# Will this change to a Trainium2 kernel pass its check?

The kernel runs 3 model parts in a row (amd135, samvit, qwen05) on the 8 cores of one Trainium2 chip. It is written with Tile and Bass and kept as a source tree under src/, which a build step joins into one file. The check builds it, runs it in the instruction-level simulator with the race detector on, and compares the outputs with a reference. The source before the change passes.

## The change

~~~diff
--- a/src/amd135/attend.py
+++ b/src/amd135/attend.py
@@ -1,11 +1,12 @@
-from src.amd135 import columns, scores
+from src.amd135 import columns, gather, scores
 from src.amd135.config import GROUPS, ORDER, WINDOWS
 from src.common import out, pe, softmax
+from src.common.kinds import ACT
 BEHIND = {(0, 0): [7], (0, 1): [8], (0, 2): [9], (0, 3): [10, 11], (1, 0): [12], (1, 1): [13], (1, 2): [14]}
 def unit(k, r, i):
     kind, j = ORDER[i]
     if kind == "E" and j % 2 == 0:
-        k.pe.wait_ge(k.s.kf[r][j // 2], 16)
+        k.pe.wait_ge(gather.arrived(k.s, r, j // 2), 16)
     {"E": scores.early, "L": scores.late, "T": scores.flip}[kind](k, r, j)
 def emit(k, r):
     s = k.s
@@ -38,4 +39,5 @@
     for g in range(GROUPS):
         for w in range(WINDOWS):
             softmax.weights(k, 12 * r + 4 * g + w, 128 - 32 * w, 32 if w == 1 else 0)
+    k.act.preload_act_table(ACT.Silu)
 
--- a/src/amd135/finish.py
+++ b/src/amd135/finish.py
@@ -1,7 +1,8 @@
+from src.amd135.config import LAYERS
 from src.common import exchange
 def hand_over(k, value):
     t, s = k.t, k.s
-    k.pool.wait_ge(s.x, value)
-    exchange.wait_credits(k, s.crd, 1)
+    k.pool.wait_ge(s.xb, value)
+    exchange.wait_credits(k, s.crd, LAYERS)
     exchange.scatter_rows(k, t.xs[:], t.xb[:], s.xa, s.lxa)
 
--- a/src/amd135/gather.py
+++ b/src/amd135/gather.py
@@ -4,14 +4,16 @@
 from src.common.kinds import BF, P
 def buffers(k):
     shared = lambda name, shape: k.nc.dram_tensor(name, shape, BF, addr_space="Shared")
-    k.keys_all = [[shared(f"keys{r}{g}", [P, 8, 256]) for g in range(PIECES)] for r in range(LAYERS)]
+    k.keys_all = [{g: shared(f"keys{r}{g}", [P, 8, 256]) for g in range(1, PIECES)} for r in range(LAYERS)]
     k.values_all = [shared(f"values{r}", [P, 8, 780]) for r in range(LAYERS)]
 def keys_and_values(k, r):
     t, s = k.t, k.s
+    if r:
+        exchange.wait_credits(k, s.crd, r)
     for g in range(PIECES):
         k.pool.wait_ge(s.kt, 3 * r + g + 1)
         piece = t.kT[:, 2 * g : 2 * g + 2].rearrange("p c n -> p (c n)")
-        exchange.gather(k, k.keys_all[r][g][:, :, :], piece, s.ka[r][g], s.lk)
+        exchange.gather(k, k.keys_all[r][g][:, :, :] if g else t.kg[:, :, 0:256], piece, s.ka[r][g], s.lk)
     k.pool.wait_ge(s.va, r + 1)
     exchange.gather_rows(k, k.values_all[r][:, :, :], t.vA[:].rearrange("p h e -> p (h e)"), (s.vr0, s.vr1)[r], s.lv)
     in_order(k, r)
@@ -20,7 +22,7 @@
     if r:
         sp.wait_ge(s.pvd, 12 * r)
         sp.wait_ge(s.kl, 6 * r)
-    for g in range(PIECES):
+    for g in range(1, PIECES):
         sp.wait_ge(s.ka[r][g], exchange.SHARED)
         sp.dma_start(t.kg[:, :, 256 * g : 256 * g + 256], k.keys_all[r][g][:, :, :]).then_inc(s.kf[r][g], 16)
     sp.wait_ge((s.vr0, s.vr1)[r], exchange.SHARED)
@@ -30,11 +32,13 @@
     src = t.kg[:].rearrange("p r (h b i) -> p h b r i", h=PAIRS, b=8)
     for hp in range(PAIRS):
         if hp % 2 == 0:
-            k.pool.wait_ge(s.kf[r][hp // 2], 16)
+            k.pool.wait_ge(arrived(s, r, hp // 2), 16)
         out = t.kt[:, hp].rearrange("p (b r i) -> p b r i", b=8, r=8)
         k.pool.tensor_copy(out, src[:, hp]).then_inc(s.kl, 1)
-def release(k):
+def arrived(s, r, g):
+    return s.kf[r][g] if g else s.ka[r][0]
+def release(k, r):
     s = k.s
-    k.pool.wait_ge(s.pvd, 12 * LAYERS)
+    k.pool.wait_ge(s.pvd, 12 * r + 12)
     exchange.give_credits(k, s.crd, s.crl)
 
--- a/src/amd135/mlp.py
+++ b/src/amd135/mlp.py
@@ -61,6 +61,7 @@
             a.wait_ge(s.th, 4 * r + j)
             dst = t.hidT[:, 4 * j - 4 : 4 * j].rearrange("p c n -> p (c n)")
             a.copy(dst, t.bank16(6 + (j - 1) % 2)[:, 0:512]).then_inc(s.hT2, 1)
+    a.preload_act_table(ACT.Exp)
 def dve(k, r):
     t, s, v = k.t, k.s, k.dve
     for j in range(UNITS):
--- a/src/common/arena.py
+++ b/src/common/arena.py
@@ -54,7 +54,7 @@
     ("vp", [2, 780], BF, "@kt+3072"),
     ("kn", [4, 1024], BF, "@kg"),
     ("kpos", [4, 8, P], BF, "@vg"),
-    ("xq", [896], BF, "@kg+8192"),
+    ("xq", [768], BF, "@kg+8192"),
     ("pgh", [8, 14], BF, "@pT+6208"),
     ("pgx", [8, 14], F32, "@vg+8192"),
     ("pgt", [8, P], BF, "@kg+9984"),
@@ -81,6 +81,7 @@
     ("ph", [7, 2], BF, "@pT+2496"),
     ("px", [7, 2], F32, "@pT+2560"),
     ("pt", [P], BF, "@pT+5952"),
+    ("mx", [28], BF, "@pT+6464"),
     ("sq", [80], BF, "@pT+2624"),
     ("hq", [80], BF, "@pT+2816"),
     ("yp", [112], F32, "@pT+3008"),
--- a/src/common/consts.py
+++ b/src/common/consts.py
@@ -2,14 +2,13 @@
 from concourse import bass
 from src.common.kinds import ALU, BF, CORES, F32, NEG, P
 GAINS = [
-    ("samvit_g_a", 24, 6), ("samvit_b_a", 30, 6), ("samvit_g_m", 36, 6), ("samvit_b_m", 42, 6), ("qwen05_g_a", 60, 7),
-    ("qwen05_g_m", 67, 7),
+    ("samvit_g_a", 24, 6), ("samvit_b_a", 30, 6), ("samvit_g_m", 36, 6), ("samvit_b_m", 42, 6),
 ]
 CHUNKED = [
-    ("samvit_b_q", 48, 0, 6), ("samvit_b_k", 54, 6, 6), ("qwen05_b_q", 74, 12, 7), ("qwen05_b_k", 81, 19, 1),
-    ("qwen05_b_v", 82, 20, 1),
+    ("samvit_b_q", 48, 0, 6), ("samvit_b_k", 54, 6, 6), ("qwen05_g_a", 60, 12, 7), ("qwen05_g_m", 67, 19, 7),
+    ("qwen05_b_q", 74, 26, 7), ("qwen05_b_k", 81, 33, 1), ("qwen05_b_v", 82, 34, 1),
 ]
-TURNS, NROWS = 21, 23
+TURNS, NROWS = 35, 37
 NVEC = 85
 BROWS = [("samvit_b_v", 0, 1), ("samvit_b_o", 1, 1), ("samvit_b_up", 2, 2), ("samvit_b_down", 4, 1)]
 def token(i, core):
@@ -112,10 +111,8 @@
     k.pe.transpose(columns, t.vrow[0:NROWS, :], t.eye[0:NROWS, 0, 0:NROWS]).then_inc(s.lv2, 1)
     v.wait_ge(s.lv2, 1)
     v.tensor_scalar(t.vecs[:, 48:54], columns[:, 0:6], 0.125, None, ALU.mult)
-    v.tensor_copy(t.vecs[:, 54:60], columns[:, 6:12])
-    v.tensor_copy(t.vecs[:, 74:NVEC], columns[:, 12:NROWS]).then_inc(s.lv2, 1)
+    v.tensor_copy(t.vecs[:, 54:NVEC], columns[:, 6:NROWS]).then_inc(s.lv2, 1)
     v.tensor_copy(t.vecs[:, 24:48], t.gains[:, 24:48])
-    v.tensor_copy(t.vecs[:, 60:74], t.gains[:, 60:74])
     v.tensor_copy(t.turn[:], t.tabT[:].rearrange("p (n f) -> p n f", n=5))
     own = t.eye[:, 1, 0:2].unsqueeze(1).broadcast_to([P, 7, 2])
     v.tensor_scalar(t.mnew[:].rearrange("p (g b) -> p g b", b=2), own, -NEG, NEG, ALU.mult, ALU.add)
--- a/src/common/halves.py
+++ b/src/common/halves.py
@@ -15,11 +15,14 @@
     k.act.copy(t.po[:], t.pair(2)[:, 0:768]).then_inc(s.po, 1)
     k.pool.wait_ge(s.po, i + 1)
     sends.to_neighbour(k, [(t.pr[:], t.po[:], s.px, 16)], s.lpx)
-def residual(k, i, out):
+def residual(k, i, ready, more):
     t, s, v = k.t, k.s, k.dve
     v.wait_ge(s.px, 16 * i + 16)
     v.tensor_tensor(t.x[:], t.x[:], t.pr[:], ALU.add).then_inc(s.xr, 1)
     v.wait_ge(s.dn, 2 * i + 2)
     v.wait_ge(s.xr, i + 1)
-    v.tensor_tensor(out, t.x[:], t.pair(0)[:, 0:768], ALU.add).then_inc(s.x, 1)
+    v.tensor_tensor(t.xb[:], t.x[:], t.pair(0)[:, 0:768], ALU.add).then_inc(s.xb, 1)
+    if more:
+        v.wait_ge(s.xb, ready)
+        v.tensor_tensor(t.x[:], t.x[:], t.pair(0)[:, 0:768], ALU.add).then_inc(s.x, 1)
 
--- a/src/common/norm.py
+++ b/src/common/norm.py
@@ -1,14 +1,12 @@
 from src.common.kinds import ACT, ALU
 from src.common.pe import flips
-def rms(k, n, need, gains, eps):
+def rms(k, n, gains, eps):
     t, s = k.t, k.s
-    k.act.wait_ge(s.x, need)
+    k.act.wait_ge(s.xb, n)
     if n and n % 2 == 0:
         k.act.wait_ge(s.lpx, 8 * n)
-    k.act.activation(t.ra[:], t.x[:], ACT.Square, scale=768.0**-0.5, accum_out=t.stat[:, 0:1]).then_inc(s.ss, 1)
-    k.dve.wait_ge(s.x, need)
-    k.dve.tensor_copy(t.xb[:], t.x[:]).then_inc(s.xb, 1)
-    turn(k, n)
+    k.act.activation(t.ra[:], t.xb[:], ACT.Square, scale=768.0**-0.5, accum_out=t.stat[:, 0:1]).then_inc(s.ss, 1)
+    turn(k, n, n)
     for half in range(2):
         k.dve.wait_ge(s.tp, 2 * n + half + 1)
         src = t.bank16(6 + half)[:, 0:384].rearrange("p (c n) -> p c n", c=3)
@@ -20,9 +18,9 @@
     k.pool.tensor_scalar(t.stat[:, 2:3], t.stat[:, 0:1], eps, None, ALU.add).then_inc(s.st3, 1)
     k.pool.wait_ge(s.st3, n + 1)
     k.pool.tensor_tensor(t.stat[:, 1:2], t.stat[:, 2:3], t.stat[:, 15:16], ALU.pow).then_inc(s.rs, 1)
-def turn(k, n):
+def turn(k, n, ready):
     t, s = k.t, k.s
-    k.pe.wait_ge(s.xb, n + 1)
+    k.pe.wait_ge(s.xb, ready)
     for half in range(2):
         flips(k.pe, t.bank16(6 + half), t.xb, 3 * half, 3, t.eye[:, 0], 6).then_inc(s.tp, 1)
 def layer(k, n, i, need, rows, gain, bias, eps):
@@ -40,7 +38,7 @@
     k.pool.tensor_tensor(st[:, 15:16], st[:, 14:15], t.stat[:, 15:16], ALU.pow).then_inc(s.rs, 1)
     v.wait_ge(s.rs, n + 1)
     v.tensor_scalar(t.xb[:], rows[:], st[:, 12:13], st[:, 15:16], ALU.subtract, ALU.mult).then_inc(s.xb, 1)
-    turn(k, n)
+    turn(k, n, n + 1)
     for c in range(6):
         if c % 3 == 0:
             v.wait_ge(s.tp, 2 * n + c // 3 + 1)
--- a/src/common/out.py
+++ b/src/common/out.py
@@ -23,8 +23,11 @@
         last = wide(k.pe, t.pair(0), t.mixT[:, c], weight(c), c == 0 and bias is None, c == 5)
     if part:
         last.then_inc(s.o, 1)
-def residual(k, r):
+def residual(k, r, ready=0):
     t, s = k.t, k.s
     k.dve.wait_ge(s.o, r + 1)
+    if ready:
+        k.dve.tensor_tensor(t.xb[:], t.x[:], t.pair(0)[:, 0:768], ALU.add).then_inc(s.xb, 1)
+        k.dve.wait_ge(s.xb, ready)
     k.dve.tensor_tensor(t.x[:], t.x[:], t.pair(0)[:, 0:768], ALU.add).then_inc(s.x, 1)
 
--- a/src/common/sends.py
+++ b/src/common/sends.py
@@ -19,7 +19,5 @@
         if rank(arm) == 0:
             for target in range(CORES):
                 rows = src[4 * target : 4 * target + 4]
-                for i, part in enumerate((slice(0, 768), slice(0, 128))):
-                    out = dst[:, 768 * i : 768 * i + part.stop]
-                    k.pool.remote_dma(out, rows[:, part], remote_sem=arrived, local_sem=left, **route(arm, target, 1, i))
+                k.pool.remote_dma(dst, rows, remote_sem=arrived, local_sem=left, **route(arm, target, 1))
 
--- a/src/qwen05/begin.py
+++ b/src/qwen05/begin.py
@@ -1,10 +1,11 @@
 from src.qwen05.config import CHUNKS
 def emit(k):
     t, s = k.t, k.s
-    k.pe.wait_ge(s.hq, 2)
+    k.pe.wait_ge(s.hq, 1)
     out = t.bank(0)[:, 0:14].rearrange("p (c b) -> p c b", b=2)
     for c in range(CHUNKS):
-        last = k.pe.matmul(out[:, c], t.xq[0:4, c : c + 890 : 7], t.eye[0:4, 0, 1:4:2], start=True, stop=True)
+        at = 128 * (c % 6)
+        last = k.pe.matmul(out[:, c], t.xq[0:4, at : at + 128], t.eye[0:4, 0, 1:4:2], start=True, stop=True)
     last.then_inc(s.qp, 1)
     k.dve.wait_ge(s.qp, 1)
     k.dve.tensor_copy(t.qx[:], out).then_inc(s.qd, 1)
--- a/src/qwen05/finish.py
+++ b/src/qwen05/finish.py
@@ -6,16 +6,15 @@
     t, s, v = k.t, k.s, k.dve
     v.wait_ge(s.y2a, 64)
     v.tensor_reduce(t.ys[:], t.yq[:].rearrange("p r n -> p n r"), X, ALU.add).then_inc(s.qd, 1)
-    v.wait_ge(s.qd, 28)
+    v.wait_ge(s.qd, 29)
     v.wait_ge(s.pgb, 16)
     x = t.pgx[:].rearrange("p r (c b) -> p c r b", b=2)
     y = t.ys[:].rearrange("p (c r b) -> p c r b", c=CHUNKS, b=2)
     v.tensor_tensor(t.yb[:].rearrange("p c (r b) -> p c r b", b=2), y, x, ALU.add).then_inc(s.qd, 1)
-    k.pe.wait_ge(s.qd, 29)
+    k.pe.wait_ge(s.qd, 30)
     for c in range(CHUNKS):
         last = k.pe.transpose(t.bank16(7)[0:16, 128 * c : 128 * c + 128], t.yb[:, c], t.eye[:, 0])
     last.then_inc(s.qp, 1)
-    v.wait_ge(s.qp, 15)
-    src = t.bank16(7)[0:16, 0:896].rearrange("t (c p) -> t p c", c=CHUNKS)
-    v.tensor_copy(t.yo[0:16, :].rearrange("t (p c) -> t p c", c=CHUNKS), src).then_inc(s.qd, 1)
+    v.wait_ge(s.qp, 16)
+    v.tensor_copy(t.yo[0:16, :], t.bank16(7)[0:16, 0:896]).then_inc(s.qd, 1)
 
--- a/src/qwen05/mix.py
+++ b/src/qwen05/mix.py
@@ -9,7 +9,12 @@
     pe.wait_ge(s.qa, 2)
     pe.wait_ge(s.ld[n % 10], 32 * (n // 10 + 1))
     w = t.qw[:].rearrange("p a (k j g) -> p a k j g", k=4, j=8)
-    sums, mixes = t.bank(0)[0:64, 0:28], t.bank(7)[0:64, 0:28]
+    for bk in range(4):
+        for jp in range(8):
+            lhsT = row(k, *cache(bk, 2 * jp), 128)
+            out = t.bank(3)[:, 14 * bk : 14 * bk + 14].rearrange("p (a g) -> p a g", a=2)
+            add(pe, out, lhsT, w[:, :, bk, jp], start=bk == 0 and jp == 0, stop=bk == 3 and jp == 7)
+    sums, fresh = t.bank(0)[0:64, 0:28], t.bank(7)[0:64, 0:28]
     for a in range(2):
         for jp in range(8):
             out = sums.rearrange("p (k g) -> p k g", k=4)
@@ -18,17 +23,22 @@
         new = t.qwn[0:2, kv].rearrange("p (g b) -> p b g", b=2)
         for_head = lambda ap: ap.rearrange("p (b k g) -> p k b g", b=2, k=2)[:, kv]
         add(pe, for_head(sums), t.ones[0:2, 0:64], new, stop=kv == 1)
-        add(pe, for_head(mixes), t.vt[0:2, 64 * kv : 64 * kv + 64], new, start=kv == 0)
-    for bk in range(4):
-        for j in range(16):
-            lhsT = row(k, *cache(bk, j), 64)
-            last = add(pe, mixes[:, 7 * bk : 7 * bk + 7], lhsT, w[:, j % 2, bk, j // 2], stop=bk == 3 and j == 15)
+        last = add(pe, for_head(fresh), t.vt[0:2, 64 * kv : 64 * kv + 64], new, start=kv == 0)
     last.then_inc(s.qp, 1)
 def leave(k):
     t, s, v = k.t, k.s, k.dve
     v.wait_ge(s.qp, 8)
+    parts = t.bank(3)[:, 0:56].rearrange("p (k a g) -> p k a g", k=4, a=2)
+    for a in range(2):
+        rows = slice(64 * a, 64 * a + 64)
+        out = t.mx[rows, :].rearrange("p (k g) -> p k g", k=4)
+        last = v.tensor_copy(out, parts[rows, :, a])
+    last.then_inc(s.qd, 1)
+    k.pe.wait_ge(s.qd, 17)
+    add(k.pe, t.bank(7)[0:64, 0:28], t.eye[:, 1, 0:64], t.mx[:], stop=True).then_inc(s.qp, 1)
     v.reciprocal(t.rq[0:64], t.bank(0)[0:64, 0:28]).then_inc(s.qd, 1)
-    v.wait_ge(s.qd, 17)
+    v.wait_ge(s.qd, 18)
+    v.wait_ge(s.qp, 9)
     for b in range(2):
         for odd in range(2):
             src = slice(14 * b + odd, 14 * b + 14, 2)
--- a/src/qwen05/mlp.py
+++ b/src/qwen05/mlp.py
@@ -7,7 +7,7 @@
     t, s, pe = k.t, k.s, k.pe
     for n in (FIRST_LOAD + 4, FIRST_LOAD + 5):
         pe.wait_ge(s.ld[n % 10], 32 * (n // 10 + 1))
-    pe.wait_ge(s.qd, 25)
+    pe.wait_ge(s.qd, 26)
     for i, name in enumerate(("gate", "up")):
         for j, (h0, hn) in enumerate(BLOCKS):
             out = t.bank(4 + i)[0:hn, 16 * j : 16 * j + 16].rearrange("p (r b) -> p r b", b=2)
@@ -17,7 +17,7 @@
     last.then_inc(s.qp, 1)
 def gates(k):
     t, s = k.t, k.s
-    k.act.wait_ge(s.qp, 13)
+    k.act.wait_ge(s.qp, 14)
     for rows, cols in ((128, slice(0, 64)), (96, slice(64, 80))):
         last = k.act.activation(t.sq[0:rows, cols], t.bank(4)[0:rows, cols], ACT.Silu)
     last.then_inc(s.qa, 1)
@@ -27,16 +27,16 @@
     last.then_inc(s.qd, 1)
 def down(k):
     t, s, pe = k.t, k.s, k.pe
-    pe.wait_ge(s.qd, 26)
+    pe.wait_ge(s.qd, 27)
     for m in range(CHUNKS):
         out = t.bank(6)[:, 16 * m : 16 * m + 16]
         for j, (_, hn) in enumerate(BLOCKS):
             n, first = at("down", j)
-            lhsT = k.t.ring[0:hn, n % 10, first + m : first + m + 890 : 7]
+            lhsT = k.t.ring[0:hn, n % 10, first + 128 * m : first + 128 * m + 128]
             last = pe.matmul(out, lhsT, t.hq[0:hn, 16 * j : 16 * j + 16], start=j == 0, stop=j == 4)
     last.then_inc(s.qp, 1)
-    k.dve.wait_ge(s.qp, 14)
+    k.dve.wait_ge(s.qp, 15)
     k.dve.tensor_copy(t.yp[:], t.bank(6)[:, 0:112]).then_inc(s.qd, 1)
-    k.pool.wait_ge(s.qd, 27)
+    k.pool.wait_ge(s.qd, 28)
     sends.to_rank0(k, lambda r: t.yq[:, r], t.yp[:], s.y2a, s.ly2, 8)
 
--- a/src/qwen05/out.py
+++ b/src/qwen05/out.py
@@ -5,29 +5,29 @@
 from src.qwen05.plan import at
 def product(k):
     t, s, pe = k.t, k.s, k.pe
-    pe.wait_ge(s.qd, 18)
+    pe.wait_ge(s.qd, 19)
     out = t.bank(2)[:, 0:14].rearrange("p (m b) -> p m b", b=2)
     for m in range(CHUNKS):
         for c in range(CHUNKS):
             n, first = at("o", c)
-            last = pe.matmul(out[:, m], row(k, n, first + m, 890)[:, ::7], t.qo[:, c], start=c == 0, stop=c == CHUNKS - 1)
+            last = pe.matmul(out[:, m], row(k, n, first + 128 * m, 128), t.qo[:, c], start=c == 0, stop=c == CHUNKS - 1)
     last.then_inc(s.qp, 1)
-    k.dve.wait_ge(s.qp, 9)
+    k.dve.wait_ge(s.qp, 10)
     k.dve.tensor_tensor(t.px[:], t.qx[:], out, ALU.add).then_inc(s.qd, 1)
 def gather(k):
     t, s = k.t, k.s
     flat = lambda ap: ap[:].rearrange("p c b -> p (c b)")
-    k.pe.wait_ge(s.qd, 23)
+    k.pe.wait_ge(s.qd, 24)
     k.pe.transpose(t.bank16(1)[0:14, 0:128], flat(t.ph), t.eye[:, 0]).then_inc(s.qp, 1)
-    k.dve.wait_ge(s.qp, 11)
+    k.dve.wait_ge(s.qp, 12)
     k.dve.tensor_copy(t.pt[0:14], t.bank16(1)[0:14, 0:128]).then_inc(s.qd, 1)
-    k.pool.wait_ge(s.qd, 24)
+    k.pool.wait_ge(s.qd, 25)
     exchange.gather(k, t.pgt[0:14], t.pt[0:14], s.pga, s.lpg)
     exchange.gather(k, t.pgx[:], flat(t.px), s.pgb, s.lpg)
     k.pe.wait_ge(s.pga, 16)
     for r in range(8):
         last = k.pe.transpose(t.bank16(3)[:, 14 * r : 14 * r + 14], t.pgt[0:14, r], t.eye[0:14, 0, 0:14])
     last.then_inc(s.qp, 1)
-    k.dve.wait_ge(s.qp, 12)
+    k.dve.wait_ge(s.qp, 13)
     k.dve.tensor_copy(t.pgh[:].rearrange("p r n -> p (r n)"), t.bank16(3)[:, 0:112]).then_inc(s.qd, 1)
 
--- a/src/qwen05/plan.py
+++ b/src/qwen05/plan.py
@@ -1,4 +1,4 @@
-from src.common.stream import chunks, rows
+from src.common.stream import chunks
 from src.qwen05.config import FIRST_LOAD
 def at(name, c):
     if name == "q":
@@ -10,7 +10,7 @@
 def cache(bk, j):
     return FIRST_LOAD + 6, 1024 * bk + 64 * j
 def loads(k):
-    w = {n: rows(k.ins["qwen05_w_" + n][:, :], 7) for n in ("q", "k", "v", "gate", "up")}
+    w = {n: chunks(k.ins["qwen05_w_" + n][:, :]) for n in ("q", "k", "v", "gate", "up")}
     wo, wd = chunks(k.ins["qwen05_w_o"][:, :]), k.ins["qwen05_w_down"]
     past = k.ins["qwen05_v_past"][:, :, :, :].rearrange("b k (p j) e -> p (b k) (j e)", p=128)
     yield (0, w["q"][:, 0:3]), (3 * 896, w["q"][:, 3:5])
--- a/src/qwen05/scores.py
+++ b/src/qwen05/scores.py
@@ -53,4 +53,5 @@
     k.act.wait_ge(s.qp, 7)
     k.act.activation(t.qw[:], both[:, :, 0:N], ACT.Exp, scale=0.125).then_inc(s.qa, 1)
     k.act.activation(t.qwn[0:2], both[0:2, :, N : N + 14], ACT.Exp, scale=0.125).then_inc(s.qa, 1)
+    k.act.preload_act_table(ACT.Silu)
 
--- a/src/samvit/attend.py
+++ b/src/samvit/attend.py
@@ -1,4 +1,5 @@
 from src.common import out, pe, softmax
+from src.common.kinds import ACT
 from src.common.pe import add
 from src.samvit.config import AT, FIRST_COLUMNS, FIRST_UNIT, ORDER, ROUND
 HALVES = (slice(0, 64), slice(64, 128))
@@ -84,4 +85,5 @@
     softmax.mixed(k, 3 * ROUND + 2, 2, FIRST_COLUMNS + 3)
     for g in range(3):
         softmax.weights(k, FIRST_COLUMNS + g, 128)
+    k.act.preload_act_table(ACT.Gelu_apprx_tanh)
 
--- a/src/samvit/config.py
+++ b/src/samvit/config.py
@@ -5,7 +5,7 @@
 UNITS, FIRST_UNIT = 9, 42
 FIRST_COLUMNS = 24
 NORM = 4
-X0 = 5
+X0 = 4
 GU0, HID0 = 16, 8
 ORDER = [("E", 0), ("E", 1), ("T", 0), ("E", 2), ("T", 1), ("T", 2)]
 AT = {("E", 0): 0, ("E", 1): 2, ("T", 0): 4, ("E", 2): 5, ("T", 1): 7, ("T", 2): 8}
--- a/src/samvit/finish.py
+++ b/src/samvit/finish.py
@@ -1,12 +1,11 @@
 from src.common import sends
-from src.samvit.config import X0
 def begin(k):
     t, s = k.t, k.s
     k.dve.wait_ge(s.xa, 16)
     k.dve.tensor_copy(t.x[:], t.xs[:]).then_inc(s.x, 1)
 def hand_over(k):
     t, s = k.t, k.s
-    k.pool.wait_ge(s.x, X0 + 2)
+    k.pool.wait_ge(s.xb, 7)
     sends.deal(k, t.xq[0:4], t.xb[:], s.hq, s.lhq)
     sends.to_rank0(k, lambda r: k.y1_all[:, r], t.xb[:], s.y1a, s.ly1, 4)
 
--- a/src/samvit/mlp.py
+++ b/src/samvit/mlp.py
@@ -54,6 +54,7 @@
         if j >= 2:
             a.wait_ge(s.th, HID0 + j - 1)
         a.activation(t.hid[:, j % 2], t.pair(j % 2)[:, 0:768], ACT.Gelu_apprx_tanh).then_inc(s.hid, 1)
+    a.preload_act_table(ACT.Exp)
 def dve(k):
     t, s, v = k.t, k.s, k.dve
     for j in range(UNITS):
--- a/src/schedule.py
+++ b/src/schedule.py
@@ -24,7 +24,7 @@
 AMD135 = """ring kg vg kt eye mask maskw vecs cs csr x xb hT ra rb kr qr kT vA qT mE mL mT pT rs4 mix mixT sg hid hidT stat
 xs brow hank turn mnew tabT vrow gains hank32 cs2 tq tabB kn hB rB pr po"""
 SAMVIT = "ring eye vecs brow hank x xb hT kT vA qT mE mT pT rs4 mix mixT hid hidT stat lnst xs kp vp kn kpos xq hB pr po"
-QWEN05 = """ring eye vecs turn ones ones32 mnew stat kpos xq pgh pgx yq qx qa qs qm qh qk qc qg qn vt ma mb mc nm d28 qw qwn rq qo
+QWEN05 = """ring eye vecs turn ones ones32 mnew stat kpos xq pgh pgx yq qx qa qs qm qh qk qc qg qn vt ma mb mc nm d28 qw qwn rq qo mx
 ph px pt pgt sq hq yp ys yb yo"""
 def first_meeting(k):
     t, nc = k.t, k.nc
@@ -60,7 +60,7 @@
     stream.fill_all(k, q_config.FIRST_LOAD, q_plan.loads(k), used[3:])
 def amd135(k):
     s = k.s
-    shared = [d[:, :, :] for d in (*k.keys_all[0], *k.keys_all[1], *k.values_all)]
+    shared = [d[:, :, :] for d in (*k.keys_all[0].values(), *k.keys_all[1].values(), *k.values_all)]
     tensors = k.used(AMD135) + shared
     with k.tc.tile_critical(done=k.ended(tensors, (s.ep, s.ea, s.ev, s.eg, s.es))):
         consts.load_turns(k)
@@ -68,7 +68,7 @@
         for r in range(LAYERS):
             if r == 0:
                 pe.warm(k, 5, 12, early=True)
-            norm.rms(k, 2 * r, 2 * r, consts.gain(k, 6 * r), EPS)
+            norm.rms(k, 2 * r, consts.gain(k, 6 * r), EPS)
             if r == 0:
                 consts.build_turns(k)
             qkv.products(k, r)
@@ -85,21 +85,20 @@
             out.turn(k, r, 1)
             out.turned(k, r, 1)
             out.product(k, r, 1, weight)
-            out.residual(k, r)
-            if r == 1:
-                gather.release(k)
-            norm.rms(k, 2 * r + 1, 2 * r + 1, consts.gain(k, 12 + 6 * r), EPS)
+            out.residual(k, r, 2 * r + 1)
+            gather.release(k, r)
+            norm.rms(k, 2 * r + 1, consts.gain(k, 12 + 6 * r), EPS)
             halves.swap_rows(k, r, True)
             if r == 1:
                 consts.build_later(k)
             mlp.emit(k, r)
             halves.send_part(k, r)
-            halves.residual(k, r, k.t.xb[:] if r == LAYERS - 1 else k.t.x[:])
+            halves.residual(k, r, 2 * r + 2, r < LAYERS - 1)
         finish.hand_over(k, 2 * LAYERS)
-        for sem, n in ((s.lk, 48 * LAYERS), (s.lv, 16 * LAYERS), (s.crl, 16)):
+        for sem, n in ((s.lk, 48 * LAYERS), (s.lv, 16 * LAYERS), (s.crl, 16 * LAYERS)):
             k.pool.wait_ge(sem, n)
         k.pool.wait_ge(s.lxa, 16)
-        k.close((s.dn, 4), (s.po, 2), (s.x, 4))
+        k.close((s.dn, 4), (s.po, 2), (s.xb, 4))
 def samvit(k):
     s = k.s
     tensors = k.used(SAMVIT) + [k.y0_all[:, :, :], k.y1_all[:, :, :]]
@@ -123,12 +122,12 @@
         halves.swap_rows(k, sam_config.ROUND, False)
         sam_mlp.emit(k)
         halves.send_part(k, sam_config.ROUND)
-        halves.residual(k, sam_config.ROUND, k.t.xb[:])
+        halves.residual(k, sam_config.ROUND, 7, False)
         sam_finish.hand_over(k)
         k.sp.wait_ge(s.y0a, 32)
         for sem, n in ((s.lpk, 16), (s.lpv, 16), (s.ly0, 4), (s.ly1, 4), (s.lhx, 56), (s.lpx, 48)):
             k.pool.wait_ge(sem, n)
-        k.close((s.dn, 6), (s.po, 3), (s.x, 7))
+        k.close((s.dn, 6), (s.po, 3), (s.xb, 7))
 def qwen05(k):
     t, s = k.t, k.s
     tensors = k.used(QWEN05)
@@ -144,7 +143,7 @@
         q_mix.products(k)
         q_mix.leave(k)
         q_out.product(k)
-        q_norm.emit(k, t.px[:], q_config.G_M, t.ph[:], 9, 19, 3)
+        q_norm.emit(k, t.px[:], q_config.G_M, t.ph[:], 10, 20, 3)
         q_out.gather(k)
         q_mlp.products(k)
         q_mlp.gates(k)
@@ -154,8 +153,8 @@
             k.pool.wait_ge(sem, n)
         for arm in k.pool.switch_core_id(n=128):
             if arm.logical % 8 == 0:
-                k.pool.wait_ge(s.lhq, 16)
-        k.close((s.qp, 15), (s.qa, 3), (s.qd, 30))
+                k.pool.wait_ge(s.lhq, 8)
+        k.close((s.qp, 16), (s.qa, 3), (s.qd, 31))
 def run(k):
     nc = k.nc
     k.y1_all = nc.dram_tensor("y1_all", [P, CORES, 768], BF)
~~~

## Review

The change moves group 0 of the keys straight into kg, drops copies and re-counts s.xb, s.x, s.qd and s.qp. Hazards named: the ranks meeting in kg, lost waits at s.xb and s.x, mx in pT. What do the later lines of src/schedule.py and its closes order?

~~~text
$ cat -n src/schedule.py | sed -n '80,159p'
80	            if r == 0:
81	                consts.spread_bias(k)
82	            attend.emit(k, r)
83	            weight = lambda c, r=r: stream.row(k, *plan.narrow(r, plan.WO + c), 768)
84	            out.product(k, r, 0, weight)
85	            out.turn(k, r, 1)
86	            out.turned(k, r, 1)
87	            out.product(k, r, 1, weight)
88	            out.residual(k, r)
89	            if r == 1:
90	                gather.release(k)
91	            norm.rms(k, 2 * r + 1, 2 * r + 1, consts.gain(k, 12 + 6 * r), EPS)
92	            halves.swap_rows(k, r, True)
93	            if r == 1:
94	                consts.build_later(k)
95	            mlp.emit(k, r)
96	            halves.send_part(k, r)
97	            halves.residual(k, r, k.t.xb[:] if r == LAYERS - 1 else k.t.x[:])
98	        finish.hand_over(k, 2 * LAYERS)
99	        for sem, n in ((s.lk, 48 * LAYERS), (s.lv, 16 * LAYERS), (s.crl, 16)):
100	            k.pool.wait_ge(sem, n)
101	        k.pool.wait_ge(s.lxa, 16)
102	        k.close((s.dn, 4), (s.po, 2), (s.x, 4))
103	def samvit(k):
104	    s = k.s
105	    tensors = k.used(SAMVIT) + [k.y0_all[:, :, :], k.y1_all[:, :, :]]
106	    with k.tc.tile_critical(done=k.ended(tensors, (s.ep, s.ea, s.ev, s.eg, s.es))):
107	        feed_more(k)
108	        norm.layer(k, sam_config.NORM, 0, (s.xa, 16), k.t.xs, sam_config.G_A, sam_config.B_A, sam_config.EPS)
109	        sam_finish.begin(k)
110	        sam_qkv.products(k)
111	        sam_qkv.leave(k)
112	        swap.keys_and_values(k)
113	        swap.send_input(k)
114	        cache.turn(k)
115	        sam_attend.emit(k)
116	        weight = lambda i: stream.row(k, *sam_plan.narrow(sam_plan.WO + i), 768)
117	        out.product(k, sam_config.ROUND, 0, weight, (sam_qkv.bias(k, sam_config.B_O), k.t.brow))
118	        out.turn(k, sam_config.ROUND, 1)
119	        out.turned(k, sam_config.ROUND, 1)
120	        out.product(k, sam_config.ROUND, 1, weight)
121	        out.residual(k, sam_config.ROUND)
122	        norm.layer(k, sam_config.NORM + 1, 1, (s.x, sam_config.X0 + 1), k.t.x, sam_config.G_M, sam_config.B_M, sam_config.EPS)
123	        halves.swap_rows(k, sam_config.ROUND, False)
124	        sam_mlp.emit(k)
125	        halves.send_part(k, sam_config.ROUND)
126	        halves.residual(k, sam_config.ROUND, k.t.xb[:])
127	        sam_finish.hand_over(k)
128	        k.sp.wait_ge(s.y0a, 32)
129	        for sem, n in ((s.lpk, 16), (s.lpv, 16), (s.ly0, 4), (s.ly1, 4), (s.lhx, 56), (s.lpx, 48)):
130	            k.pool.wait_ge(sem, n)
131	        k.close((s.dn, 6), (s.po, 3), (s.x, 7))
132	def qwen05(k):
133	    t, s = k.t, k.s
134	    tensors = k.used(QWEN05)
135	    with k.tc.tile_critical(done=k.ended(tensors, (s.ep, s.ea, s.ev, s.eg, s.es))):
136	        begin.emit(k)
137	        q_norm.emit(k, t.qx[:], q_config.G_A, t.qh[:], 1, 1, 0)
138	        q_finish.clear(k)
139	        q_qkv.products(k)
140	        q_qkv.turns(k)
141	        q_scores.products(k)
142	        q_scores.maxima(k)
143	        q_scores.weights(k)
144	        q_mix.products(k)
145	        q_mix.leave(k)
146	        q_out.product(k)
147	        q_norm.emit(k, t.px[:], q_config.G_M, t.ph[:], 9, 19, 3)
148	        q_out.gather(k)
149	        q_mlp.products(k)
150	        q_mlp.gates(k)
151	        q_mlp.down(k)
152	        q_finish.emit(k)
153	        for sem, n in ((s.lpg, 32), (s.ly2, 8)):
154	            k.pool.wait_ge(sem, n)
155	        for arm in k.pool.switch_core_id(n=128):
156	            if arm.logical % 8 == 0:
157	                k.pool.wait_ge(s.lhq, 16)
158	        k.close((s.qp, 15), (s.qa, 3), (s.qd, 30))
159	def run(k):
~~~

The closes at 102, 131 and 158 are shown; pgh spans pT+6208 to 6432 (8 times 14 times 2 bytes). What else lies in pT near 6464 to 6520, where mx goes?

~~~text
$ cat -n src/common/arena.py | sed -n '80,150p'
80	    ("qo", [7, 2], BF, "@pT+2432"),
81	    ("ph", [7, 2], BF, "@pT+2496"),
82	    ("px", [7, 2], F32, "@pT+2560"),
83	    ("pt", [P], BF, "@pT+5952"),
84	    ("sq", [80], BF, "@pT+2624"),
85	    ("hq", [80], BF, "@pT+2816"),
86	    ("yp", [112], F32, "@pT+3008"),
87	    ("ys", [112], F32, "@pT+3456"),
88	    ("yb", [7, 16], BF, "@pT+3904"),
89	    ("yo", [896], BF, "@pT+4160"),
90	    ("tabA", [384], F32, "@hidT"),
91	    ("tabB", [512], F32, "@mix"),
92	    ("tq", [1], F32, "@mix+2048"),
93	    ("cs2", [2, 32], BF, None),
94	    ("knock", [16], BF, None),
95	    ("knocks", [8, 16], BF, None),
96	]
97	BANKS = 8
98	class Arena:
99	    def __init__(self, nc):
100	        size, at = {}, {}
101	        top = 0
102	        for name, shape, kind, place in ROWS:
103	            n = BYTES[kind]
104	            for d in shape:
105	                n *= d
106	            size[name] = n
107	            if place is None:
108	                at[name] = top
109	                top += -(-n // 64) * 64
110	            else:
111	                host, _, more = place[1:].partition("+")
112	                at[name] = at[host] + int(more or 0)
113	        base = -(-nc.sbuf_base // 64) * 64
114	        self.slab = nc.alloc_sbuf_tensor("arena", [P, top + base - nc.sbuf_base], mybir.dt.uint8)
115	        self.names = [row[0] for row in ROWS]
116	        for name, shape, kind, _ in ROWS:
117	            setattr(self, name, nc.alloc_sbuf_tensor_at(name, [P, *shape], kind, offset=base + at[name]))
118	        self.pairs = [nc.alloc_psum_tensor(f"pair{i}", [P, 1024], F32) for i in range(BANKS // 2)]
119	    def bank(self, i):
120	        return self.pairs[i // 2][:, 512 * (i % 2) : 512 * (i % 2) + 512]
121	    def bank16(self, i):
122	        return self.bank(i).bitcast(BF)
123	    def pair(self, i):
124	        return self.pairs[i]
~~~

yo 4160+1792=5952, pt to 6208, pgh to 6432 leave 6464 to 6520 free for mx in the listed rows. What does src/amd135/gather.py do in full, so that the direct write of group 0 into kg can be set against its readers?

~~~text
$ cat -n src/amd135/gather.py | sed -n '1,60p'
1	from src.amd135.config import LAYERS, PAIRS
2	from src.amd135.qkv import PIECES
3	from src.common import exchange
4	from src.common.kinds import BF, P
5	def buffers(k):
6	    shared = lambda name, shape: k.nc.dram_tensor(name, shape, BF, addr_space="Shared")
7	    k.keys_all = [[shared(f"keys{r}{g}", [P, 8, 256]) for g in range(PIECES)] for r in range(LAYERS)]
8	    k.values_all = [shared(f"values{r}", [P, 8, 780]) for r in range(LAYERS)]
9	def keys_and_values(k, r):
10	    t, s = k.t, k.s
11	    for g in range(PIECES):
12	        k.pool.wait_ge(s.kt, 3 * r + g + 1)
13	        piece = t.kT[:, 2 * g : 2 * g + 2].rearrange("p c n -> p (c n)")
14	        exchange.gather(k, k.keys_all[r][g][:, :, :], piece, s.ka[r][g], s.lk)
15	    k.pool.wait_ge(s.va, r + 1)
16	    exchange.gather_rows(k, k.values_all[r][:, :, :], t.vA[:].rearrange("p h e -> p (h e)"), (s.vr0, s.vr1)[r], s.lv)
17	    in_order(k, r)
18	def fetch(k, r):
19	    t, s, sp = k.t, k.s, k.sp
20	    if r:
21	        sp.wait_ge(s.pvd, 12 * r)
22	        sp.wait_ge(s.kl, 6 * r)
23	    for g in range(PIECES):
24	        sp.wait_ge(s.ka[r][g], exchange.SHARED)
25	        sp.dma_start(t.kg[:, :, 256 * g : 256 * g + 256], k.keys_all[r][g][:, :, :]).then_inc(s.kf[r][g], 16)
26	    sp.wait_ge((s.vr0, s.vr1)[r], exchange.SHARED)
27	    sp.dma_start(t.vg[:], k.values_all[r][:, :, :]).then_inc(s.vf, 16)
28	def in_order(k, r):
29	    t, s = k.t, k.s
30	    src = t.kg[:].rearrange("p r (h b i) -> p h b r i", h=PAIRS, b=8)
31	    for hp in range(PAIRS):
32	        if hp % 2 == 0:
33	            k.pool.wait_ge(s.kf[r][hp // 2], 16)
34	        out = t.kt[:, hp].rearrange("p (b r i) -> p b r i", b=8, r=8)
35	        k.pool.tensor_copy(out, src[:, hp]).then_inc(s.kl, 1)
36	def release(k):
37	    s = k.s
38	    k.pool.wait_ge(s.pvd, 12 * LAYERS)
39	    exchange.give_credits(k, s.crd, s.crl)
~~~

How does src/common/exchange.py gather, give credits and wait for them, and what does each increment on which semaphore?

~~~text
$ cat -n src/common/exchange.py | sed -n '1,80p'
1	from src.common.kinds import CORES
2	ARRIVED = 16
3	SHARED = 32
4	def gather(k, dst, src, arrived, left):
5	    k.pool.remote_dma_broadcast_einops(dst, src, remote_sem=arrived, local_sem=left, repeat="R p f -> S p R f")
6	def gather_rows(k, dst, src, arrived, left):
7	    k.pool.remote_dma_broadcast_einops(dst, src, remote_sem=arrived, local_sem=left, repeat="R (b i) f -> S (R i) b f", sizes={"i": 16})
8	def scatter_rows(k, dst, src, arrived, left):
9	    k.pool.remote_dma_broadcast_einops(dst, src, remote_sem=arrived, local_sem=left, rearrange="R (S i) f -> S (R i) f", sizes={"i": 16})
10	def give_credits(k, credit, left):
11	    k.pool.remote_sem_update_broadcast(remote_sem=credit, local_sem=left, replica_group_size=CORES)
12	def wait_credits(k, credit, rounds):
13	    k.pool.wait_ge(credit, ARRIVED * rounds)
~~~

The gather lines showed the group 0 path. The first norm now reads xb: who writes xb and x before that, and which lines in src/ touch xb, x and their semaphores?

~~~text
$ grep -rnE 't\.xb\b|t\.x\b|s\.xb|s\.x\b|t\.xq|s\.hq|lhq|keys_all|s\.ss\b|s\.tp\b' src
src/qwen05/begin.py:4:    k.pe.wait_ge(s.hq, 2)
src/qwen05/begin.py:7:        last = k.pe.matmul(out[:, c], t.xq[0:4, c : c + 890 : 7], t.eye[0:4, 0, 1:4:2], start=True, stop=True)
src/samvit/finish.py:6:    k.dve.tensor_copy(t.x[:], t.xs[:]).then_inc(s.x, 1)
src/samvit/finish.py:9:    k.pool.wait_ge(s.x, X0 + 2)
src/samvit/finish.py:10:    sends.deal(k, t.xq[0:4], t.xb[:], s.hq, s.lhq)
src/samvit/finish.py:11:    sends.to_rank0(k, lambda r: k.y1_all[:, r], t.xb[:], s.y1a, s.ly1, 4)
src/schedule.py:63:    shared = [d[:, :, :] for d in (*k.keys_all[0], *k.keys_all[1], *k.values_all)]
src/schedule.py:97:            halves.residual(k, r, k.t.xb[:] if r == LAYERS - 1 else k.t.x[:])
src/schedule.py:102:        k.close((s.dn, 4), (s.po, 2), (s.x, 4))
src/schedule.py:122:        norm.layer(k, sam_config.NORM + 1, 1, (s.x, sam_config.X0 + 1), k.t.x, sam_config.G_M, sam_config.B_M, sam_config.EPS)
src/schedule.py:126:        halves.residual(k, sam_config.ROUND, k.t.xb[:])
src/schedule.py:131:        k.close((s.dn, 6), (s.po, 3), (s.x, 7))
src/schedule.py:157:                k.pool.wait_ge(s.lhq, 16)
src/common/norm.py:5:    k.act.wait_ge(s.x, need)
src/common/norm.py:8:    k.act.activation(t.ra[:], t.x[:], ACT.Square, scale=768.0**-0.5, accum_out=t.stat[:, 0:1]).then_inc(s.ss, 1)
src/common/norm.py:9:    k.dve.wait_ge(s.x, need)
src/common/norm.py:10:    k.dve.tensor_copy(t.xb[:], t.x[:]).then_inc(s.xb, 1)
src/common/norm.py:13:        k.dve.wait_ge(s.tp, 2 * n + half + 1)
src/common/norm.py:19:    k.pool.wait_ge(s.ss, n + 1)
src/common/norm.py:25:    k.pe.wait_ge(s.xb, n + 1)
src/common/norm.py:27:        flips(k.pe, t.bank16(6 + half), t.xb, 3 * half, 3, t.eye[:, 0], 6).then_inc(s.tp, 1)
src/common/norm.py:42:    v.tensor_scalar(t.xb[:], rows[:], st[:, 12:13], st[:, 15:16], ALU.subtract, ALU.mult).then_inc(s.xb, 1)
src/common/norm.py:46:            v.wait_ge(s.tp, 2 * n + c // 3 + 1)
src/common/halves.py:21:    v.tensor_tensor(t.x[:], t.x[:], t.pr[:], ALU.add).then_inc(s.xr, 1)
src/common/halves.py:24:    v.tensor_tensor(out, t.x[:], t.pair(0)[:, 0:768], ALU.add).then_inc(s.x, 1)
src/common/signals.py:11:kn ck cka ckv hq lhq
src/common/consts.py:36:    nc.sync.dma_start(t.xb[:], x[k.me])
src/common/consts.py:46:    v.tensor_copy(t.x[:], t.xb[:])
src/common/out.py:29:    k.dve.tensor_tensor(t.x[:], t.x[:], t.pair(0)[:, 0:768], ALU.add).then_inc(s.x, 1)
src/amd135/finish.py:4:    k.pool.wait_ge(s.x, value)
src/amd135/finish.py:6:    exchange.scatter_rows(k, t.xs[:], t.xb[:], s.xa, s.lxa)
src/amd135/gather.py:7:    k.keys_all = [[shared(f"keys{r}{g}", [P, 8, 256]) for g in range(PIECES)] for r in range(LAYERS)]
src/amd135/gather.py:14:        exchange.gather(k, k.keys_all[r][g][:, :, :], piece, s.ka[r][g], s.lk)
src/amd135/gather.py:25:        sp.dma_start(t.kg[:, :, 256 * g : 256 * g + 256], k.keys_all[r][g][:, :, :]).then_inc(s.kf[r][g], 16)
~~~

The search pointed to consts.py lines 36 and 46 for xb and x, and the new mix product rests on eye. What does src/common/consts.py load and build, in which order?

~~~text
$ cat -n src/common/consts.py | sed -n '1,78p'
1	import numpy as np
2	from concourse import bass
3	from src.common.kinds import ALU, BF, CORES, F32, NEG, P
4	GAINS = [
5	    ("samvit_g_a", 24, 6), ("samvit_b_a", 30, 6), ("samvit_g_m", 36, 6), ("samvit_b_m", 42, 6), ("qwen05_g_a", 60, 7),
6	    ("qwen05_g_m", 67, 7),
7	]
8	CHUNKED = [
9	    ("samvit_b_q", 48, 0, 6), ("samvit_b_k", 54, 6, 6), ("qwen05_b_q", 74, 12, 7), ("qwen05_b_k", 81, 19, 1),
10	    ("qwen05_b_v", 82, 20, 1),
11	]
12	TURNS, NROWS = 21, 23
13	NVEC = 85
14	BROWS = [("samvit_b_v", 0, 1), ("samvit_b_o", 1, 1), ("samvit_b_up", 2, 2), ("samvit_b_down", 4, 1)]
15	def token(i, core):
16	    return 128 * (i // 16) + 16 * core + i % 16
17	def tables(nc):
18	    p = np.arange(P)
19	    eye = np.eye(P, dtype=np.float32)
20	    stack = (p[:, None] % 64 == p[None, :]).astype(np.float32)
21	    a = nc.inline_tensor(np.concatenate([eye, stack, eye[::-1]], axis=1), name="tab_eye")
22	    keys = np.array([token(i, c) for c in range(CORES) for i in range(64)], np.float32)
23	    b = nc.inline_tensor(keys[None, :], name="tab_keys")
24	    e = p % 64
25	    turned, sign = (e + 32) % 64, np.where(e < 32, -1.0, 1.0)
26	    picks = [(e, 1.0), (64 + e, 1.0), (turned, sign), (64 + turned, sign), (p - e + turned, sign)]
27	    d = nc.inline_tensor(np.concatenate([(p[:, None] == q) * f for q, f in picks], axis=1).astype(np.float32), name="tab_turn")
28	    rows = np.array([[[token(i % 64, c)] for i in range(P)] for c in range(CORES)], np.float32)
29	    c = nc.inline_tensor(rows, name="tab_rows")
30	    return a, b, c, d
31	def load(k):
32	    nc, t, ins = k.nc, k.t, k.ins
33	    a, k.tab_keys, k.tab_rows, k.tab_turn = tables(nc)
34	    x = ins["amd135_x"][:, :].rearrange("(j r i) f -> r j i f", r=CORES, i=16)
35	    k.me = nc.sync.partition_id()
36	    nc.sync.dma_start(t.xb[:], x[k.me])
37	    nc.scalar.dma_start(t.tabA[:], a[:, :])
38	    for i, name in enumerate(("amd135_g_a", "amd135_g_m")):
39	        out = t.gains[:, 12 * i : 12 * i + 12].rearrange("p (l c) -> p l c", l=2)
40	        nc.scalar.dma_start(out, ins[name][:, :].rearrange("l (p c) -> p l c", c=6))
41	def build(k):
42	    nc, t = k.nc, k.t
43	    v = nc.vector
44	    v.tensor_copy(t.eye[:], t.tabA[:].rearrange("p (n f) -> p n f", n=3))
45	    v.tensor_copy(t.vecs[:, 0:24], t.gains[:, 0:24])
46	    v.tensor_copy(t.x[:], t.xb[:])
47	    nc.gpsimd.memset(t.stat[:, 15:16], -0.5)
48	    nc.gpsimd.memset(t.vA[:], 1.0)
49	    nc.gpsimd.memset(t.mE[:], 0.0)
50	    nc.gpsimd.memset(t.mT[:], 0.0)
51	    nc.gpsimd.memset(t.pT[:, 1], 0.0)
52	    nc.gpsimd.memset(t.ones[:], 1.0)
53	    nc.gpsimd.memset(t.ones32[:], 1.0)
54	    nc.gpsimd.memset(t.brow[:], 0.0)
55	def load_turns(k):
56	    t, s, ins = k.t, k.s, k.ins
57	    me = k.act.partition_id()
58	    for j, name in enumerate(("amd135_cos", "amd135_sin")):
59	        turn = ins[name][:, :].rearrange("(j r i) f -> r j i f", r=CORES, i=16)
60	        k.act.dma_start(t.cs2[:, j], turn[me]).then_inc(s.lt, 16)
61	def load_masks(k):
62	    t, s = k.t, k.s
63	    k.sp.dma_start(t.tq[:], k.tab_rows[k.me]).then_inc(s.lm, 16)
64	    k.sp.dma_start(t.tabB[:], k.tab_keys[:, :].broadcast_to([P, 512])).then_inc(s.lm, 16)
65	def build_turns(k):
66	    t, s, v = k.t, k.s, k.dve
67	    v.wait_ge(s.lt, 32)
68	    v.tensor_copy(t.cs[:, 0:2], t.cs2[:])
69	    v.tensor_scalar(t.cs[:, 2:4], t.cs2[:], 0.125, None, ALU.mult).then_inc(s.ct, 1)
70	    v.wait_ge(s.ct, 1)
71	def build_masks(k):
72	    t, s, v = k.t, k.s, k.dve
73	    v.wait_ge(s.lm, 32)
74	    v.tensor_scalar(t.mask[:], t.tabB[:].rearrange("p (r i) -> p r i", r=8), t.tq[:], NEG, ALU.is_gt, ALU.mult).then_inc(s.ct, 1)
75	    v.wait_ge(s.ct, 2)
76	    rows = t.mask[:, :, 0:32].rearrange("p r (u i) -> p u r i", u=2)
77	    v.tensor_copy(t.maskw[:].rearrange("p u (r i) -> p u r i", r=8), rows).then_inc(s.ct, 1)
78	    k.pe.wait_ge(s.ct, 3)
~~~

The last lines showed xb loaded by DMA and block 1 of eye as the p modulo 64 stack. What waits in src/common/norm.py order x?

~~~text
$ cat -n src/common/norm.py | sed -n '1,55p'
1	from src.common.kinds import ACT, ALU
2	from src.common.pe import flips
3	def rms(k, n, need, gains, eps):
4	    t, s = k.t, k.s
5	    k.act.wait_ge(s.x, need)
6	    if n and n % 2 == 0:
7	        k.act.wait_ge(s.lpx, 8 * n)
8	    k.act.activation(t.ra[:], t.x[:], ACT.Square, scale=768.0**-0.5, accum_out=t.stat[:, 0:1]).then_inc(s.ss, 1)
9	    k.dve.wait_ge(s.x, need)
10	    k.dve.tensor_copy(t.xb[:], t.x[:]).then_inc(s.xb, 1)
11	    turn(k, n)
12	    for half in range(2):
13	        k.dve.wait_ge(s.tp, 2 * n + half + 1)
14	        src = t.bank16(6 + half)[:, 0:384].rearrange("p (c n) -> p c n", c=3)
15	        k.dve.tensor_tensor(t.hT[:, 3 * half : 3 * half + 3], src, gains(3 * half, 3 * half + 3), ALU.mult).then_inc(s.ht, 1)
16	    root(k, n, eps)
17	def root(k, n, eps):
18	    t, s = k.t, k.s
19	    k.pool.wait_ge(s.ss, n + 1)
20	    k.pool.tensor_scalar(t.stat[:, 2:3], t.stat[:, 0:1], eps, None, ALU.add).then_inc(s.st3, 1)
21	    k.pool.wait_ge(s.st3, n + 1)
22	    k.pool.tensor_tensor(t.stat[:, 1:2], t.stat[:, 2:3], t.stat[:, 15:16], ALU.pow).then_inc(s.rs, 1)
23	def turn(k, n):
24	    t, s = k.t, k.s
25	    k.pe.wait_ge(s.xb, n + 1)
26	    for half in range(2):
27	        flips(k.pe, t.bank16(6 + half), t.xb, 3 * half, 3, t.eye[:, 0], 6).then_inc(s.tp, 1)
28	def layer(k, n, i, need, rows, gain, bias, eps):
29	    t, s, v = k.t, k.s, k.dve
30	    v.wait_ge(*need)
31	    st = t.lnst
32	    for half in range(2):
33	        last = v.bn_stats(st[:, 6 * half : 6 * half + 6], rows[:, 384 * half : 384 * half + 384])
34	    last.then_inc(s.bn, 1)
35	    v.wait_ge(s.bn, 2 * i + 1)
36	    v.bn_aggr(st[:, 12:14], st[:, 0:12]).then_inc(s.bn, 1)
37	    k.pool.wait_ge(s.bn, 2 * i + 2)
38	    k.pool.tensor_scalar(st[:, 14:15], st[:, 13:14], eps, None, ALU.add).then_inc(s.st3, 1)
39	    k.pool.wait_ge(s.st3, n + 1)
40	    k.pool.tensor_tensor(st[:, 15:16], st[:, 14:15], t.stat[:, 15:16], ALU.pow).then_inc(s.rs, 1)
41	    v.wait_ge(s.rs, n + 1)
42	    v.tensor_scalar(t.xb[:], rows[:], st[:, 12:13], st[:, 15:16], ALU.subtract, ALU.mult).then_inc(s.xb, 1)
43	    turn(k, n)
44	    for c in range(6):
45	        if c % 3 == 0:
46	            v.wait_ge(s.tp, 2 * n + c // 3 + 1)
47	        src = t.bank16(6 + c // 3)[:, 128 * (c % 3) :][:, 0:128]
48	        g, b = t.vecs[:, gain + c : gain + c + 1], t.vecs[:, bias + c : bias + c + 1]
49	        last = v.tensor_scalar(t.hT[:, c], src, g, b, ALU.mult, ALU.add)
50	        if c % 3 == 2:
51	            last.then_inc(s.ht, 1)
~~~

The x add now reads pair(0) after s.xb is raised. What does src/amd135/mlp.py do on the engines?

~~~text
$ cat -n src/amd135/mlp.py | sed -n '1,80p'
1	from src.amd135.plan import down, gate, up
2	from src.common.kinds import ACT, ALU
3	from src.common.pe import flips, wide
4	from src.common.stream import row
5	UNITS = 4
6	def emit(k, r):
7	    for j in range(UNITS):
8	        gate_up(k, r, j)
9	        if j:
10	            turn(k, r, j - 1)
11	    turn(k, r, UNITS - 1)
12	    product(k, r, 1)
13	    product(k, r, 0)
14	    act(k, r)
15	    dve(k, r)
16	def gate_up(k, r, j):
17	    t, s, pe = k.t, k.s, k.pe
18	    if j >= 2:
19	        pe.wait_ge(s.hid, 4 * r + j - 1)
20	        pe.wait_ge(s.hx, 8 * r + 8)
21	    for side, place in enumerate((gate, up)):
22	        for c in range(6):
23	            n, at = place(r, c)
24	            if j == 0:
25	                if side == 0 and c % 3 == 0:
26	                    pe.wait_ge(s.ht, 4 * r + 3 + c // 3)
27	                if c == 0:
28	                    pe.wait_ge(s.ld[n % 10], 32 * (n // 10 + 1))
29	            rows = (t.hT, t.hB)[j // 2][:, c]
30	            last = pe.matmul(t.bank(2 * (j % 2) + side), rows, row(k, n, at + 512 * (j % 2), 512), start=c == 0, stop=c == 5)
31	        last.then_inc(s.gu, 1)
32	def turn(k, r, j):
33	    t, s = k.t, k.s
34	    k.pe.wait_ge(s.hid, 4 * r + j + 1)
35	    if j >= 2:
36	        k.pe.wait_ge(s.hT2, 4 * r + j - 1)
37	    flips(k.pe, t.bank16(6 + j % 2), t.hid[:, j % 2], 0, 4, t.eye[:, 0], 4).then_inc(s.th, 1)
38	def product(k, r, side):
39	    t, s, pe = k.t, k.s, k.pe
40	    pe.wait_ge(s.hT2, 4 * r + 4)
41	    for c in range(8):
42	        n, at = down(r, c)
43	        if side == 1 and c == 0:
44	            pe.wait_ge(s.ld[n % 10], 32 * (n // 10 + 1))
45	        last = wide(pe, t.pair(2 * side), t.hidT[:, 8 * side + c], row(k, n, at, 768), c == 0, c == 7)
46	    last.then_inc(s.dn, 1)
47	def act(k, r):
48	    t, s, a = k.t, k.s, k.act
49	    a.wait_ge(s.rs, 2 * r + 2)
50	    a.wait_ge(s.hk, 8)
51	    for j in range(UNITS + 1):
52	        if j < UNITS:
53	            a.wait_ge(s.gu, 8 * r + 2 * j + 1)
54	            if 4 * r + j >= 2:
55	                a.wait_ge(s.hid, 4 * r + j - 1)
56	            if j == 2:
57	                a.wait_ge(s.rx, 16 * r + 16)
58	            over = (t.stat[:, 1:2], t.rB[:])[j // 2]
59	            a.activation(t.sg[:, j % 2], t.bank(2 * (j % 2)), ACT.Silu, scale=over).then_inc(s.sg, 1)
60	        if j:
61	            a.wait_ge(s.th, 4 * r + j)
62	            dst = t.hidT[:, 4 * j - 4 : 4 * j].rearrange("p c n -> p (c n)")
63	            a.copy(dst, t.bank16(6 + (j - 1) % 2)[:, 0:512]).then_inc(s.hT2, 1)
64	def dve(k, r):
65	    t, s, v = k.t, k.s, k.dve
66	    for j in range(UNITS):
67	        v.wait_ge(s.gu, 8 * r + 2 * j + 2)
68	        v.wait_ge(s.sg, 4 * r + j + 1)
69	        if 4 * r + j >= 2:
70	            v.wait_ge(s.th, 4 * r + j - 1)
71	        up_, over = t.bank(2 * (j % 2) + 1), (t.stat[:, 1:2], t.rB[:])[j // 2]
72	        v.scalar_tensor_tensor(t.hid[:, j % 2, 0:512], up_, over, t.sg[:, j % 2], ALU.mult, ALU.mult).then_inc(s.hid, 1)
~~~

What do products and leave in src/qwen05/mix.py order, and which counts stand there?

~~~text
$ cat -n src/qwen05/mix.py | sed -n '1,50p'
1	from src.common.kinds import ALU
2	from src.common.pe import add
3	from src.common.stream import row
4	from src.qwen05.config import FIRST_LOAD
5	from src.qwen05.plan import cache
6	def products(k):
7	    t, s, pe = k.t, k.s, k.pe
8	    n = FIRST_LOAD + 6
9	    pe.wait_ge(s.qa, 2)
10	    pe.wait_ge(s.ld[n % 10], 32 * (n // 10 + 1))
11	    w = t.qw[:].rearrange("p a (k j g) -> p a k j g", k=4, j=8)
12	    sums, mixes = t.bank(0)[0:64, 0:28], t.bank(7)[0:64, 0:28]
13	    for a in range(2):
14	        for jp in range(8):
15	            out = sums.rearrange("p (k g) -> p k g", k=4)
16	            add(pe, out, t.ones[:, 0:64], w[:, a, :, jp], start=a == 0 and jp == 0)
17	    for kv in range(2):
18	        new = t.qwn[0:2, kv].rearrange("p (g b) -> p b g", b=2)
19	        for_head = lambda ap: ap.rearrange("p (b k g) -> p k b g", b=2, k=2)[:, kv]
20	        add(pe, for_head(sums), t.ones[0:2, 0:64], new, stop=kv == 1)
21	        add(pe, for_head(mixes), t.vt[0:2, 64 * kv : 64 * kv + 64], new, start=kv == 0)
22	    for bk in range(4):
23	        for j in range(16):
24	            lhsT = row(k, *cache(bk, j), 64)
25	            last = add(pe, mixes[:, 7 * bk : 7 * bk + 7], lhsT, w[:, j % 2, bk, j // 2], stop=bk == 3 and j == 15)
26	    last.then_inc(s.qp, 1)
27	def leave(k):
28	    t, s, v = k.t, k.s, k.dve
29	    v.wait_ge(s.qp, 8)
30	    v.reciprocal(t.rq[0:64], t.bank(0)[0:64, 0:28]).then_inc(s.qd, 1)
31	    v.wait_ge(s.qd, 17)
32	    for b in range(2):
33	        for odd in range(2):
34	            src = slice(14 * b + odd, 14 * b + 14, 2)
35	            out = t.qo[64 * odd : 64 * odd + 64, :, b]
36	            last = v.tensor_tensor(out, t.bank(7)[0:64, src], t.rq[0:64, src], ALU.mult)
37	    last.then_inc(s.qd, 1)
~~~

Which lines in src/qwen05 wait on or raise s.qd, s.qp and s.qa?

~~~text
$ grep -rnE 's\.(qd|qp|qa|hq|pgb|y2a)\b' src/qwen05
src/qwen05/mix.py:9:    pe.wait_ge(s.qa, 2)
src/qwen05/mix.py:26:    last.then_inc(s.qp, 1)
src/qwen05/mix.py:29:    v.wait_ge(s.qp, 8)
src/qwen05/mix.py:30:    v.reciprocal(t.rq[0:64], t.bank(0)[0:64, 0:28]).then_inc(s.qd, 1)
src/qwen05/mix.py:31:    v.wait_ge(s.qd, 17)
src/qwen05/mix.py:37:    last.then_inc(s.qd, 1)
src/qwen05/norm.py:6:    v.wait_ge(s.qd, dve)
src/qwen05/norm.py:7:    v.tensor_tensor(t.qs[:], x, x, ALU.mult).then_inc(s.qd, 1)
src/qwen05/norm.py:8:    v.tensor_tensor(t.qa[:], x, g, ALU.mult).then_inc(s.qd, 1)
src/qwen05/norm.py:9:    k.pe.wait_ge(s.qd, dve + 1)
src/qwen05/norm.py:11:    k.pe.matmul(sums, t.ones32[:], t.qs[:].rearrange("p c b -> p (c b)"), start=True, stop=True).then_inc(s.qp, 1)
src/qwen05/norm.py:12:    v.wait_ge(s.qp, pe + 1)
src/qwen05/norm.py:13:    v.tensor_reduce(t.qm[:, 0:2], sums.rearrange("p (c b) -> p b c", b=2), X, ALU.add).then_inc(s.qd, 1)
src/qwen05/norm.py:14:    k.pool.wait_ge(s.qd, dve + 3)
src/qwen05/norm.py:20:    v.tensor_tensor(out, t.qa[:], r, ALU.mult).then_inc(s.qd, 1)
src/qwen05/mlp.py:10:    pe.wait_ge(s.qd, 25)
src/qwen05/mlp.py:17:    last.then_inc(s.qp, 1)
src/qwen05/mlp.py:20:    k.act.wait_ge(s.qp, 13)
src/qwen05/mlp.py:23:    last.then_inc(s.qa, 1)
src/qwen05/mlp.py:24:    k.dve.wait_ge(s.qa, 3)
src/qwen05/mlp.py:27:    last.then_inc(s.qd, 1)
src/qwen05/mlp.py:30:    pe.wait_ge(s.qd, 26)
src/qwen05/mlp.py:37:    last.then_inc(s.qp, 1)
src/qwen05/mlp.py:38:    k.dve.wait_ge(s.qp, 14)
src/qwen05/mlp.py:39:    k.dve.tensor_copy(t.yp[:], t.bank(6)[:, 0:112]).then_inc(s.qd, 1)
src/qwen05/mlp.py:40:    k.pool.wait_ge(s.qd, 27)
src/qwen05/mlp.py:41:    sends.to_rank0(k, lambda r: t.yq[:, r], t.yp[:], s.y2a, s.ly2, 8)
src/qwen05/finish.py:7:    v.wait_ge(s.y2a, 64)
src/qwen05/finish.py:8:    v.tensor_reduce(t.ys[:], t.yq[:].rearrange("p r n -> p n r"), X, ALU.add).then_inc(s.qd, 1)
src/qwen05/finish.py:9:    v.wait_ge(s.qd, 28)
src/qwen05/finish.py:10:    v.wait_ge(s.pgb, 16)
src/qwen05/finish.py:13:    v.tensor_tensor(t.yb[:].rearrange("p c (r b) -> p c r b", b=2), y, x, ALU.add).then_inc(s.qd, 1)
src/qwen05/finish.py:14:    k.pe.wait_ge(s.qd, 29)
src/qwen05/finish.py:17:    last.then_inc(s.qp, 1)
src/qwen05/finish.py:18:    v.wait_ge(s.qp, 15)
src/qwen05/finish.py:20:    v.tensor_copy(t.yo[0:16, :].rearrange("t (p c) -> t p c", c=CHUNKS), src).then_inc(s.qd, 1)
src/qwen05/begin.py:4:    k.pe.wait_ge(s.hq, 2)
src/qwen05/begin.py:8:    last.then_inc(s.qp, 1)
src/qwen05/begin.py:9:    k.dve.wait_ge(s.qp, 1)
src/qwen05/begin.py:10:    k.dve.tensor_copy(t.qx[:], out).then_inc(s.qd, 1)
(83 lines in all)
~~~

The qd chain adds up: mx 17, rq 18, qo 19, px 20, norm to 24, then 25 to 31 as in the change. The x add is unguarded by s.x and stays open. The ordering of kg readers before release still stands open. What do columns in src/amd135/columns.py wait for before they raise s.pvd?

~~~text
$ cat -n src/amd135/columns.py | sed -n '1,50p'
1	from src.amd135.config import UNITS, first_unit
2	from src.common import softmax
3	from src.common.pe import add
4	HALVES = (slice(0, 64), slice(64, 128))
5	FIRST = (0, 0, 64, 96)
6	def scores(k, r, g, w):
7	    t, s, pe = k.t, k.s, k.pe
8	    m, n = 12 * r + 4 * g + w, 128 - 32 * w
9	    if w == 0:
10	        pe.wait_ge(s.kl, 6 * r + 2 * g + 2)
11	        pe.wait_ge(s.mxf, UNITS * r + first_unit("T", g) + 1)
12	    pair = softmax.open_columns(k, m)
13	    for hd in range(2):
14	        hp, base = 2 * g + hd, 2 * n * hd
15	        for u in range(2):
16	            for a, h in enumerate(HALVES):
17	                out = pair[:, 512 * a + base + u * n :][:, 0:n]
18	                kb = 2 * w + u
19	                add(pe, out, t.kt[h, hp, 128 * kb : 128 * kb + 128], t.qT[h, hp, 32 * w :], start=hd == 0 and u == 0)
20	        for a in range(2):
21	            out = pair[:, 512 * a + base :][:, 0 : 2 * n]
22	            softmax.add_maxima(k, out, a, hd, t.mT[:, g, 32 * w :], n, 2)
23	    for u in range(2):
24	        for a, h in enumerate(HALVES):
25	            out = pair[:, 512 * a :][:, 0 : 4 * n].rearrange("p (h u n) -> p h u n", h=2, u=2)[:, :, u, 0:32]
26	            one = t.eye[h, 1, 0:32].unsqueeze(1).broadcast_to([64, 2, 32])
27	            last = add(pe, out, t.maskw[h, u], one, stop=u == 1)
28	    last.then_inc(s.st, 1)
29	def values(k, r, g, w):
30	    t, s, pe = k.t, k.s, k.pe
31	    m, lo = 12 * r + 4 * g + w, FIRST[w]
32	    n = 128 - lo
33	    pe.wait_ge(s.ex, m + 1)
34	    if w == 0:
35	        pe.wait_ge(s.va, r + 1)
36	        pe.wait_ge(s.vf, 16 * r + 16)
37	        if 3 * r + g:
38	            pe.wait_ge(s.mi, 3 * r + g)
39	    for hd in range(2):
40	        for a in range(2):
41	            hl = 2 * hd + a
42	            v0 = 65 * (4 * g + hl)
43	            for u in range(2):
44	                at = (2 * hd + u) * n
45	                out = t.bank(3)[lo:128, 65 * hl : 65 * hl + 65]
46	                first, end = w == 0 and hl == 0 and u == 0, w == 3 and hl == 3 and u == 1
47	                last = add(pe, out, t.pT[:, m % 4, a, at : at + n], t.vg[:, 2 * w + u, v0 : v0 + 65], start=first, stop=end)
48	    last.then_inc(s.pvd, 1)
~~~

columns.py line 10 waits for s.kl up to 6r+2g+2, so pvd 12r+12 covers every reordering copy of kg. A later DVE operation raises s.ht after the x add. What guards kT, source of the key broadcast, when round 1 overwrites it in src/amd135/qkv.py?

~~~text
$ cat -n src/amd135/qkv.py | sed -n '10,78p'
10	    for i, (first, pair) in enumerate(((WK, 0), (WQ, 2), (WV, 1))):
11	        for c in range(6):
12	            if i == 0 and c in (0, 3):
13	                pe.wait_ge(s.ht, 4 * r + (1 if c == 0 else 2))
14	            n, at = narrow(r, first + c)
15	            if n > ready:
16	                pe.wait_ge(s.ld[n % 10], 32 * (n // 10 + 1))
17	                ready = n
18	            last = wide(pe, t.pair(pair), t.hT[:, c], row(k, n, at, 768), c == 0, c == 5)
19	            if i == 1 and c in (2, 4):
20	                keys_side(k, r, c // 2 - 1)
21	        last.then_inc(s.qkv, 1)
22	        if i == 1:
23	            keys_side(k, r, 2)
24	    queries_side(k, r)
25	def keys_side(k, r, g):
26	    t, s = k.t, k.s
27	    k.pe.wait_ge(s.kr, 4 * r + g + 1)
28	    if g == 2:
29	        k.pe.wait_ge(s.kt, 3 * r + 1)
30	    flips(k.pe, t.bank16(6 + g % 2), t.kr, 2 * g, 2, t.eye[:, 0]).then_inc(s.tk, 1)
31	def queries_side(k, r):
32	    t, s = k.t, k.s
33	    k.pe.wait_ge(s.kr, 4 * r + 4)
34	    k.pe.wait_ge(s.kt, 3 * r + 2)
35	    flips(k.pe, t.bank16(7), t.qr, 0, 6, t.eye[:, 0]).then_inc(s.tk, 1)
36	def turn(k, bank, which, c0, c1, out, n):
37	    t, s, v = k.t, k.s, k.dve
38	    h = (c1 - c0) // 64
39	    quarter = lambda ap: ap.rearrange("p (h t e) -> p h t e", t=2, e=32)
40	    src, a, b = quarter(t.pair(bank)[:, c0:c1]), quarter(t.ra[:, c0:c1]), quarter(t.rb[:, c0:c1])
41	    cos = t.csr[:, 2 * which].unsqueeze(1).unsqueeze(1).broadcast_to([P, h, 2, 32])
42	    sin = t.csr[:, 2 * which + 1].unsqueeze(1).broadcast_to([P, h, 32])
43	    v.tensor_tensor(a, src, cos, ALU.mult)
44	    v.scalar_tensor_tensor(b[:, :, 0], src[:, :, 1], -1.0, sin, ALU.mult, ALU.mult)
45	    v.tensor_tensor(b[:, :, 1], src[:, :, 0], sin, ALU.mult).then_inc(s.rp, 1)
46	    v.wait_ge(s.rp, n + 1)
47	    v.tensor_tensor(out[:, c0:c1], t.ra[:, c0:c1], t.rb[:, c0:c1], ALU.add).then_inc(s.kr, 1)
48	def turns(k, r):
49	    t, s, v = k.t, k.s, k.dve
50	    v.wait_ge(s.rs, 2 * r + 1)
51	    v.tensor_scalar(t.csr[:], t.cs[:], t.stat[:, 1:2], None, ALU.mult).then_inc(s.cs, 1)
52	    v.wait_ge(s.qkv, 3 * r + 1)
53	    v.wait_ge(s.cs, r + 1)
54	    for g in range(PIECES):
55	        turn(k, 0, 0, 256 * g, 256 * g + 256, t.kr, 4 * r + g)
56	    v.wait_ge(s.qkv, 3 * r + 2)
57	    v.wait_ge(s.kr, 4 * r + 3)
58	    turn(k, 2, 1, 0, 768, t.qr, 4 * r + 3)
59	    v.wait_ge(s.tk, 4 * r + 4)
60	    v.tensor_copy(t.qT[:].rearrange("p c n -> p (c n)"), t.bank16(7)[:, 0:768]).then_inc(s.qt, 1)
61	def leave(k, r):
62	    t, s, a = k.t, k.s, k.act
63	    a.wait_ge(s.rs, 2 * r + 1)
64	    if r:
65	        a.wait_ge(s.lk, 48 * r)
66	        a.wait_ge(s.lv, 16 * r)
67	    for g in range(PIECES):
68	        a.wait_ge(s.tk, 4 * r + g + 1)
69	        dst = t.kT[:, 2 * g : 2 * g + 2].rearrange("p c n -> p (c n)")
70	        a.copy(dst, t.bank16(6 + g % 2)[:, 0:256]).then_inc(s.kt, 1)
71	    a.wait_ge(s.qkv, 3 * r + 3)
72	    src = t.pair(1)[:, 0:768].rearrange("p (h e) -> p h e", e=64)
73	    a.activation(t.vA[:, :, 0:64], src, ACT.Copy, scale=t.stat[:, 1:2]).then_inc(s.va, 1)
~~~

qkv.py lines 65 and 66 hold the round 1 overwrite of kT and vA until lk is 48 and lv is 16, so the broadcast sources are guarded. The run is to show whether the changed kernel passes, with the score readers and the detector's rule on x not read.

## Verdict

1. Key group 0 now lands directly in kg. Before, fetch held it behind pvd 12 and kl 6; now round 1 sends wait for crd 16, given after pvd 12. columns.py line 10 puts the reordering copies before pvd. The order to the early score readers is likely, not read. The broadcast sources are guarded by qkv.py lines 65-66.
2. Round 1 credits follow a core's round 1 keys, sent after every core's first credit; hand-over waits for 32.
3. xb comes first, x second. consts.py line 36 loads xb for norm 0. s.xb runs 1 to 4, then 5, 6, 7; s.x runs 1 to 3, begin 4, out 5, matching X0=4.
4. The later x add reads pair(0) after s.xb. The next writers wait for s.ht (mlp.py line 26, qkv.py line 13), raised by a later vector operation. x is reread with no direct wait on s.x; the cross-engine chain likely orders it. This risk weighs most.
5. mx spans pT+6464 to 6520, above pgh's end 6432. Block 1 of eye is the p modulo 64 stack, so the halves sum; qd runs 17 to 31, qp to 16.
6. Outcome: likely passes.

Forecast: passes.

## The check

~~~text
tile_stack_amd135_samvit_qwen05.py: 43 modules, 1721 lines
Relative error of output 0 in the simulator: 5.972e-03
Relative error of output 1 in the simulator: 7.598e-03
Relative error of output 2 in the simulator: 8.243e-03
1 passed
~~~

## What the pass rests on

The changed kernel passed, with relative errors of 5.972e-03, 7.598e-03 and 8.243e-03, so the forecast was right. The pass shows nothing of the choice it rests on. Does the round 1 credit wait in src/amd135/gather.py hold the direct write of key group 0 away from the round 0 readers of kg?

The wait for 16 credits before the round 1 gathers in keys_and_values holds each sender until every core has passed pvd 12, after its round 0 copies out of kg columns 0 to 255. Group 0 is the piece that now arrives in kg with no local fetch behind waits on pvd and kl. Without the credit wait, a remote write of round 1 has no order after another core's round 0 reads of kg, likely the Pool reordering copies, and the race detector should report it.

~~~diff
--- a/src/amd135/gather.py
+++ b/src/amd135/gather.py
@@ -8,8 +8,6 @@
     k.values_all = [shared(f"values{r}", [P, 8, 780]) for r in range(LAYERS)]
 def keys_and_values(k, r):
     t, s = k.t, k.s
-    if r:
-        exchange.wait_credits(k, s.crd, r)
     for g in range(PIECES):
         k.pool.wait_ge(s.kt, 3 * r + g + 1)
         piece = t.kT[:, 2 * g : 2 * g + 2].rearrange("p c n -> p (c n)")
~~~

The run should fail with a data race: RaceCondition on kg between a remote key write of round 1 from one core and a read of kg of round 0 on another core, likely a Pool tensor_copy in in_order or a tensor engine read.

~~~text
tile_stack_amd135_samvit_qwen05.py: 43 modules, 1719 lines
E   concourse.bass_interp.WorkerRaceCondition: Worker process crashed during simulation: 3 (exit code 1), 4 (exit code 1), 5 (exit code 1), 6 (exit code 1), 7 (exit code 1), 8 (exit code 1)
E   Worker 3 raised bass_rust.RaceCondition: Multi-core race on timed_kernel/kg_95: prior op issued by core 2, current op issued by core 0 (detected on core 2)
E   WRITE(timed_kernel/kg_95) without proper synchronization with prior op READ(timed_kernel/kg_95) which is core 2 PE instruction #79, but this WRITE is only synchronized with core 2 PE instructions through #60.
E   Prior Instruction I-474 :  PE Matmult wait:S[ka00]>=16 out=[dt.float32@pair0_set:[[1024, 128], [1, 512]]] in=[dt.bfloat16@timed_kernel/kg_95_set:[[6144, 64], [768, 8], [1, 64]], dt.bfloat16@timed_kernel/qT_122_set:[[768, 64], [1, 128]]] start_tensor_calc=True stop_tensor_calc=False tile_size=(64, 128) tile_position=(0, 0)  layer=timed_kernel
E   Current Instruction I-1955 :  PL RemoteDMABroadcastHostgenTriggerAnt wait:S[kt]>=4 out=[dt.bfloat16@timed_kernel/kg_95_set:[[6144, 128], [768, 8], [1, 256]]] in=[dt.bfloat16@timed_kernel/kT_120_set:[[768, 128], [1, 256]]] contiguous_bytes=512 remote_sem=190 remote_sem_name=ka10 local_sem_update=SyncUpdate(sync_type='semaphore', id=117, ant_name='lk', update_mode='sem-add-imm', update_value=16, update_reg=None) src_stride_d=0 src_stride_i=262144 src_stride_j=0 dst_stride_s=1536 dst_stride_i=262144 dst_stride_j=0 dim_i=128 dim_j=1 dst_shared=False cce=0 cce_dtype=0 replica_group_size=8 port_peer_only=False  layer=timed_kernel
E   Prior READ AP: PhysicalAccessPattern(ap=[[6144, 64], [768, 8], [1, 64]], offset=0, dtype=dt.bfloat16, dynamic_ap_info=None, memref='timed_kernel/kg_95', memsetref='timed_kernel/kg_95_set', shape_register=None, bass_ap=None)
E   Current WRITE AP: PhysicalAccessPattern(ap=[[6144, 128], [1, 256]], offset=0, dtype=dt.bfloat16, dynamic_ap_info=None, memref='timed_kernel/kg_95', memsetref='timed_kernel/kg_95_set', shape_register=None, bass_ap=None)
E   Shadow view of prior READ:206
E   Shadow view of current WRITE:196
E   Prior Instruction Traceback:
E     File "test_sim_stack_amd135_samvit_qwen05.py", line 1161, in test_tile_stack_amd135_samvit_qwen05
E       _rtest()
E     File "test_sim_stack_amd135_samvit_qwen05.py", line 867, in test_tile_stack_amd135_samvit_qwen05
E       _ret = tile_stack_amd135_samvit_qwen05_kernel(tc, ins, outs)
E     File "src/main.py:20, in tile_stack_amd135_samvit_qwen05_kernel
E       schedule__run(common_ctx__Ctx(tc, ins, outs))
E     File "src/schedule.py:166, in schedule__run
E       schedule__amd135(k)
E     File "src/schedule.py:82, in schedule__amd135
E       amd135_attend__emit(k, r)
E     File "src/amd135/attend.py:17, in amd135_attend__emit
E       amd135_attend__unit(k, r, i)
E     File "src/amd135/attend.py:10, in amd135_attend__unit
E       {"E": amd135_scores__early, "L": amd135_scores__late, "T": amd135_scores__flip}[kind](k, r, j)
E     File "src/amd135/scores.py:12, in amd135_scores__early
E       common_pe__add(k.pe, banks[a], t.qT[h, hp], keys[h], start=True)
E     File "src/common/pe.py:17, in common_pe__add
E       return pe.matmul(out, lhsT, rhs, start=start, stop=stop, skip_group_check=True)
E   Current Instruction Traceback:
E     File "test_sim_stack_amd135_samvit_qwen05.py", line 1161, in test_tile_stack_amd135_samvit_qwen05
E       _rtest()
E     File "test_sim_stack_amd135_samvit_qwen05.py", line 867, in test_tile_stack_amd135_samvit_qwen05
E       _ret = tile_stack_amd135_samvit_qwen05_kernel(tc, ins, outs)
E     File "src/main.py:20, in tile_stack_amd135_samvit_qwen05_kernel
E       schedule__run(common_ctx__Ctx(tc, ins, outs))
E     File "src/schedule.py:166, in schedule__run
E       schedule__amd135(k)
E     File "src/schedule.py:79, in schedule__amd135
E       amd135_gather__keys_and_values(k, r)
E     File "src/amd135/gather.py:14, in amd135_gather__keys_and_values
...
E       k.pool.remote_dma_broadcast_einops(dst, src, remote_sem=arrived, local_sem=left, repeat="R p f -> S p R f")
E     File "concourse/bass.py", line 830, in remote_dma_broadcast_einops
E   (The other workers' errors are in this exception's `raised`, and on stderr.)
1 failed
~~~

## Why

In the changed kernel, src/amd135/gather.py broadcasts key group 0 straight into columns 0 to 255 of kg on each core. Before its round 1 gathers, Pool waits for 16 on s.crd, and release(k, 0) gives credits after s.pvd reaches 12. With that wait removed, the race detector raised RaceCondition: the round 1 broadcast from core 0 wrote kg on core 2 unordered with a PE matmul of scores.early there, which had waited for ka00. That run bears out the credit wait; no run isolates the s.xb recount, the later x add or the mx sum. In the versions that held, each round 1 write into kg stood behind a wait for round 0's pvd 12, locally in fetch or, for group 0 after the change, through credits; without the credit wait the direct write raced.

Read before the verdict: src/schedule.py:80-159, src/common/arena.py:80-150, src/amd135/gather.py:1-60, src/common/exchange.py:1-80, src/common/consts.py:1-78, src/common/norm.py:1-55, src/amd135/mlp.py:1-80, src/qwen05/mix.py:1-50, src/amd135/columns.py:1-50, src/amd135/qkv.py:10-78.
